# Will this change to a Trainium2 kernel pass its check?

The kernel runs 3 model parts in a row (gemma270, modernb, openelm) on the 8 cores of one Trainium2 chip. It is written with Tile and Bass and kept as a source tree under src/, which a build step joins into one file. The check builds it, runs it in the instruction-level simulator with the race detector on, and compares the outputs with a reference. The source before the change passes.

## The change

~~~diff
--- a/src/common/stream.py
+++ b/src/common/stream.py
@@ -1,3 +1,4 @@
+from src.common.order import after
 START = 6
 ROW = 640
 class Stream:
@@ -8,11 +9,12 @@
         self.count, self.ring = 0, START
         self.held, self.sent = [], []
         self.waiting, self.live = [], {}
-    def aside(self, queue, name, tile, pieces):
+    def aside(self, queue, name, tile, pieces, behind=()):
         sem = self.core.tc.alloc_semaphore(name)
-        with self.core.tc.tile_critical(name=name, done={(sem, 16 * len(pieces)): [tile]}):
+        with self.core.tc.tile_critical(name=name, done={(sem, 16 * len(pieces)): [tile]}) as section:
             for place, src in pieces:
                 queue.dma_start(out=tile[place] if isinstance(place, tuple) else place, in_=src).then_inc(sem, 16)
+        after(self.core, section, *behind)
     def under_way(self, n):
         self.ring = n
     def into(self, tile, pieces):
--- a/src/gemma270/front.py
+++ b/src/gemma270/front.py
@@ -1,9 +1,9 @@
 from src.common.arena import view
-from src.common.hw import ACT
+from src.common.hw import ACT, ALU
 from src.common.matmul import cols
 from src.common.pipe import Pipe
 from src.gemma270.attend import BANK_KEYS
-from src.gemma270.config import A, B, DIM, EPS, GROUPS, HEAD
+from src.gemma270.config import A, B, DIM, EPS, G_A, G_A2, G_KN, GAINS, HEAD
 from src.gemma270.project import norm_tiles
 from src.gemma270.qkv import KeysValues, Queries, go
 TILES = (0, 1, 2), (3, 4)
@@ -45,6 +45,17 @@
             out, src = self.core.tile(name), view(self.banks[2], 4, ROWS)[:, 2 * j : 2 * j + 2, :].rearrange("p s i -> p i s")
             emit = lambda: self.nc.vector.tensor_copy(out[:].rearrange("p (i s) -> p i s", s=2), src)
             self.pipe.dve(emit, writes=[out], banks=[2])
+    def gain_columns(self):
+        out, rows, gains, v = self.banks[7][:, 256 : 256 + GAINS], self.core.tile("gain_rows"), self.core.tile("gains"), self.nc.vector
+        emit = lambda: self.nc.tensor.matmul(out, rows[:], self.ident[0:GAINS, 0:GAINS], start=True, stop=True)
+        self.pipe.pe(emit, reads=[rows, self.ident], banks=[7])
+        self.pipe.dve(lambda: v.tensor_copy(gains[:, 0:GAINS], out), writes=[gains], banks=[7])
+        def scale():
+            for first, count, scale, shift in ((G_A, 10, DIM**0.5, DIM**0.5), (G_KN, 4, HEAD**0.5, 0.0), (G_A2, 30, DIM**0.5, DIM**0.5)):
+                cut = gains[:, first : first + count]
+                done = v.tensor_scalar(cut, cut, scale, shift, ALU.mult, ALU.add)
+            return done
+        self.pipe.dve(scale, reads=[gains], writes=[gains], single=False)
     def fill(self, n):
         self.pipe.fill(self.banks[SPARE], SPARE, n)
     def run(self):
@@ -53,6 +64,7 @@
             for half in range(2):
                 self.turn_tokens(half)
                 self.columns(half, A)
+            self.gain_columns()
             self.fill(1)
             a.square(), a.scale()
             a.add_up()
@@ -64,7 +76,6 @@
             self.fill(2)
             a.norm()
             a.project_keys()
-            go(pipe, "g.go")
             self.angles()
             b.add_up()
             a.key_square(), a.turn()
@@ -72,6 +83,7 @@
             a.project_values()
             a.key_rstd(), a.combine()
             a.key(), a.value()
+            go(pipe, "g.go")
             b.scale(), b.rstd(), b.norm()
             self.fill(3)
             b.project_keys(), b.project_values()
--- a/src/gemma270/stretches.py
+++ b/src/gemma270/stretches.py
@@ -90,13 +90,16 @@
         kv.key_rstd()
         att.place(1, True)
         kv.combine()
-        go(pipe, "g.go2")
         out.project()
         kv.key()
+        go(pipe, "g.go2")
         kv.value()
         q.project(pipe, 0)
-        finish(out, between=lambda: (q.square(pipe, 0), q.project(pipe, 1), q.square(pipe, 1), pipe.fill(sums, 1, 4)))
-    return pipe.anchors, q
+        turns = [step for part in range(2) for step in q.turn(pipe, part)]
+        finish(out, between=lambda: (turns[0](), q.square(pipe, 0), q.project(pipe, 1), q.square(pipe, 1), pipe.fill(sums, 1, 4)))
+        for step in turns[1:]:
+            step()
+    return pipe.anchors
 class WideAttention(Attention):
     def __init__(self, pipe, i, wide, two, mix):
         places = {4: (wide, 0, 0), 3: (two, 0, 4), 2: (wide, 0, 0)}
@@ -185,13 +188,6 @@
         kv.value()
         q.square(pipe, 0)
     return pipe.anchors, q
-def turn_queries(core, q):
-    pipe = Pipe(core, "g1.turnB")
-    q.adopt(pipe)
-    with pipe.section():
-        for part in range(len(q.places)):
-            for step in q.turn(pipe, part):
-                step()
 def behind_a(core, ffn):
     pipe = Pipe(core, "g1.behindA")
     wide, two = pipe.bank(0, [3 * BANK_KEYS]), pipe.bank(4, [2 * BANK_KEYS])
--- a/src/schedule.py
+++ b/src/schedule.py
@@ -47,9 +47,6 @@
         stream.aside(nc.gpsimd, name, *load)
     weights = g_plan.weights(core.ins, 0)
     stream.queue([x, weights[0], turn, *weights[1:3]])
-    consts.gain_columns(core, gains, 0, g_config.GAINS)
-    root = 640.0**0.5
-    scale_gains(core, [(g_config.G_A, 10, root, root), (g_config.G_KN, 4, 16.0, 0.0), (g_config.G_A2, 30, root, root)])
 def late_tables(core):
     consts.gain_columns(core, core.tile("gain_rows2"), g_config.GAINS, 88)
     scale_gains(core, [(m_config.G_A, 24, 768.0**0.5, 0.0), (o_config.G_M, 12, 1536.0**0.5, 0.0), (o_config.G_KN, 1, 8.0, 0.0)])
@@ -57,7 +54,7 @@
     m_load.key_positions(core)
     m_load.to_columns(core)
     m_load.mask(core)
-PAUSE = 11
+PAUSE = 13
 def gemma(core):
     ex = g_qkv.exchange(core, 0)
     end, queries = g_front.front(core)
@@ -65,7 +62,8 @@
         sent = g_qkv.send(core, 0, g, ex)
     ex.close()
     rows = core.tile("gain_rows2")
-    core.stream.aside(core.nc.gpsimd, "late_gains", rows, consts.gain_pieces(rows, g_config.GAINS, m_config.gain_rows(core.ins) + o_config.gain_rows(core.ins)))
+    pieces = consts.gain_pieces(rows, g_config.GAINS, m_config.gain_rows(core.ins) + o_config.gain_rows(core.ins))
+    core.stream.aside(core.nc.gpsimd, "late_gains", rows, pieces, [sent])
     core.stream.under_way(3)
     core.stream.hold(core.tile("g.go"))
     core.stream.queue([*g_plan.weights(core.ins, 0)[3:], *g_plan.weights(core.ins, 1)[:PAUSE]])
@@ -86,7 +84,7 @@
     core.stream.release(*g_plan.gated_weights(0))
     return ffn, ex
 def second_layer(core, before, ex):
-    _, q = stretches.behind_b(core, 1, before)
+    stretches.behind_b(core, 1, before)
     sent = g_qkv.send(core, 1, B, ex)
     ex.close()
     core.stream.hold(core.tile("g.go2"))
@@ -94,7 +92,6 @@
     core.stream.under_way(2)
     core.stream.queue([*m_plan.weights(core.ins), o_plan.cache(core)[0]])
     core.stream.release("g1.w_k", "g1.w_v", "g1.w_q")
-    stretches.turn_queries(core, q)
     a, b = Ffn(core, 1, A), Ffn(core, 1, B)
     stretches.behind_a(core, a)
     core.stream.release("g1.w_o")
~~~

## Review

The change moves gain columns into the front section, moves go calls and folds turn_queries into behind_b. What does schedule.py hold around the changed lines, and in which order do the stages run?

~~~text
$ cat -n src/schedule.py | sed -n '1,80p'
1	from src.common import consts, core as core_module
2	from src.common.arena import Arena, Buf
3	from src.common.exchange import arrived
4	from src.common.hw import BF16, F32
5	from src.common.order import behind
6	from src.common.stream import Stream
7	from src.gemma270 import config as g_config, front as g_front, load as g_load, output as g_output, plan as g_plan, qkv as g_qkv, stretches
8	from src.gemma270.config import A, B
9	from src.gemma270.ffn import Ffn
10	from src.gemma270.last import Last
11	from src.modernb import attend as m_attend, config as m_config, ffn as m_ffn, load as m_load, plan as m_plan, qkv as m_qkv
12	from src.openelm import attend as o_attend, cache as o_cache, config as o_config, ffn as o_ffn, output as o_output, plan as o_plan, project as o_project, qkv as o_qkv
13	STAGES = ["load"] + g_plan.STAGES[:3] + ["late"] + g_plan.STAGES[3:]
14	STAGES += ["o.cache", "m.qkv", "m.att", "m.out", "m.ffn", "o.qkv", "o.att", "o.out", "o.ffn", "end"]
15	def buffers():
16	    shared = [
17	        Buf("tables", [168], F32, "load", "late"),
18	        Buf("gain_rows", [128], BF16, "load", "load", parts=48),
19	        Buf("gain_rows2", [128], BF16, "load", "late", parts=40),
20	        Buf("gains", [88], F32, "load", "end"),
21	        Buf("ident", [128], BF16, "load", "end"),
22	        Buf("ones", [128], BF16, "load", "end"),
23	        Buf("zeros", [512], BF16, "load", "end"),
24	        Buf("head_ones", [128], BF16, "load", "end"),
25	        Buf("turn", [128], BF16, "late", "end"),
26	        Buf("owner", [40], BF16, "late", "end"),
27	        Buf("mine", [8], F32, "load", "end"),
28	        Buf("where", [2], F32, "load", "late"),
29	        Buf("eps", [8], F32, "load", "end"),
30	    ]
31	    return shared + g_plan.buffers() + m_plan.buffers() + o_plan.buffers()
32	def scale_gains(core, parts):
33	    g = core.tile("gains")
34	    for first, count, scale, shift in parts:
35	        consts.affine(core, g[:, first : first + count], g[:, first : first + count], scale, shift)
36	def begin(core):
37	    core.act.want("Exp")
38	    consts.make(core)
39	    core.warm.start(8)
40	    g_load.key_positions(core)
41	    x, turn = g_load.loads(core)
42	    stream, nc = core.stream, core.nc
43	    gains = core.tile("gain_rows")
44	    stream.aside(nc.scalar, "gains", gains, consts.gain_pieces(gains, 0, g_config.gain_rows(core.ins)))
45	    consts.where(core)
46	    for name, load in (("angles", m_load.loads(core)), ("tables", consts.table_load(core)), ("mine", consts.mine_load(core))):
47	        stream.aside(nc.gpsimd, name, *load)
48	    weights = g_plan.weights(core.ins, 0)
49	    stream.queue([x, weights[0], turn, *weights[1:3]])
50	    consts.gain_columns(core, gains, 0, g_config.GAINS)
51	    root = 640.0**0.5
52	    scale_gains(core, [(g_config.G_A, 10, root, root), (g_config.G_KN, 4, 16.0, 0.0), (g_config.G_A2, 30, root, root)])
53	def late_tables(core):
54	    consts.gain_columns(core, core.tile("gain_rows2"), g_config.GAINS, 88)
55	    scale_gains(core, [(m_config.G_A, 24, 768.0**0.5, 0.0), (o_config.G_M, 12, 1536.0**0.5, 0.0), (o_config.G_KN, 1, 8.0, 0.0)])
56	    consts.unpack_tables(core)
57	    m_load.key_positions(core)
58	    m_load.to_columns(core)
59	    m_load.mask(core)
60	PAUSE = 11
61	def gemma(core):
62	    ex = g_qkv.exchange(core, 0)
63	    end, queries = g_front.front(core)
64	    for g in (A, B):
65	        sent = g_qkv.send(core, 0, g, ex)
66	    ex.close()
67	    rows = core.tile("gain_rows2")
68	    core.stream.aside(core.nc.gpsimd, "late_gains", rows, consts.gain_pieces(rows, g_config.GAINS, m_config.gain_rows(core.ins) + o_config.gain_rows(core.ins)))
69	    core.stream.under_way(3)
70	    core.stream.hold(core.tile("g.go"))
71	    core.stream.queue([*g_plan.weights(core.ins, 0)[3:], *g_plan.weights(core.ins, 1)[:PAUSE]])
72	    core.stream.release("g0.w_k", "g0.w_v", "g0.w_q")
73	    with behind(core, *end, sent):
74	        g_load.mask(core)
75	    return second_layer(core, *first_layer(core, queries))
76	def first_layer(core, queries):
77	    stretches.first(core, queries)
78	    end = stretches.attend_b(core)
79	    with behind(core, *end):
80	        late_tables(core)
~~~

The lines showed begin, gemma and late_tables, and that gain_rows is declared in line 18 as living from load to load, while the change reads it inside the front section. The hazards are gain_rows sharing bytes after load, bank 7 columns, the gains tile's order, g.go and PAUSE. The change puts gain_columns into front.py's section, with a matmul to bank 7 columns 256 on and DVE work on gains. Which banks, tiles and sections does front.py use around it?

~~~text
$ cat -n src/gemma270/front.py | sed -n '1,80p'
1	from src.common.arena import view
2	from src.common.hw import ACT
3	from src.common.matmul import cols
4	from src.common.pipe import Pipe
5	from src.gemma270.attend import BANK_KEYS
6	from src.gemma270.config import A, B, DIM, EPS, GROUPS, HEAD
7	from src.gemma270.project import norm_tiles
8	from src.gemma270.qkv import KeysValues, Queries, go
9	TILES = (0, 1, 2), (3, 4)
10	ROWS = 80
11	SPARE = 6
12	class Front:
13	    def __init__(self, core):
14	        self.core, self.nc = core, core.nc
15	        pipe = self.pipe = Pipe(core, "g0.front")
16	        for eps in (DIM * EPS, HEAD * EPS):
17	            core.eps(eps)
18	        self.banks = b = [pipe.bank(i, [BANK_KEYS]) for i in range(8)]
19	        at = lambda i, column=0: (b[i], column, i)
20	        work = lambda g: [core.tile(f"g.work_{x}{g.tag}") for x in "ab"]
21	        self.a = KeysValues(pipe, 0, A, at(3), at(4), at(5), at(3, 64), norm_tiles(core, A.size), work(A))
22	        self.b = KeysValues(pipe, 0, B, at(7), at(6), at(5, 256), at(7, 96), norm_tiles(core, B.size), work(B))
23	        both = [core.tile(f"g.work_{x}Q") for x in "ab"]
24	        self.qa = Queries(core, 0, A, [(b[0], 0)], both)
25	        self.qb = Queries(core, 0, B, [(b[1], 1), (b[2], 2)], both)
26	        self.x_rows, self.turn_rows, self.ident = (core.tile(t) for t in ("g.x_rows", "g.turn_rows", "ident"))
27	    def transposes(self, bank, tile, blocks):
28	        out = view(self.banks[bank], len(blocks), ROWS)
29	        def emit():
30	            for i, block in enumerate(blocks):
31	                done = self.nc.tensor.matmul(out[:, i, :], block, self.ident[0:ROWS, 0:ROWS], start=True, stop=True)
32	            return done
33	        self.pipe.pe(emit, reads=[tile, self.ident], banks=[bank])
34	    def turn_tokens(self, half):
35	        self.transposes(half, self.x_rows, [self.x_rows[:, s, cols(k)] for k in TILES[half] for s in range(2)])
36	    def columns(self, half, g):
37	        tiles, x = TILES[half], self.core.tile("g.x" + g.tag)
38	        src = view(self.banks[half], 2 * len(tiles), ROWS).rearrange("p (k s) i -> p k i s", s=2)[:, :, g.first // 2 : (g.first + g.size) // 2, :]
39	        dst = x[:, tiles[0] : tiles[-1] + 1, :].rearrange("p k (i s) -> p k i s", s=2)
40	        self.pipe.dve(lambda: self.nc.vector.tensor_copy(dst, src), writes=[(x, half)], banks=[half])
41	    def turn_angles(self):
42	        self.transposes(2, self.turn_rows, [self.turn_rows[:, j, s, :] for j in range(2) for s in range(2)])
43	    def angles(self):
44	        for j, name in enumerate(("g.cos", "g.sin")):
45	            out, src = self.core.tile(name), view(self.banks[2], 4, ROWS)[:, 2 * j : 2 * j + 2, :].rearrange("p s i -> p i s")
46	            emit = lambda: self.nc.vector.tensor_copy(out[:].rearrange("p (i s) -> p i s", s=2), src)
47	            self.pipe.dve(emit, writes=[out], banks=[2])
48	    def fill(self, n):
49	        self.pipe.fill(self.banks[SPARE], SPARE, n)
50	    def run(self):
51	        a, b, qa, pipe = self.a, self.b, self.qa, self.pipe
52	        with pipe.section(ACT.Exp):
53	            for half in range(2):
54	                self.turn_tokens(half)
55	                self.columns(half, A)
56	            self.fill(1)
57	            a.square(), a.scale()
58	            a.add_up()
59	            a.rstd()
60	            for half in range(2):
61	                self.columns(half, B)
62	            self.turn_angles()
63	            b.square()
64	            self.fill(2)
65	            a.norm()
66	            a.project_keys()
67	            go(pipe, "g.go")
68	            self.angles()
69	            b.add_up()
70	            a.key_square(), a.turn()
71	            a.key_add_up()
72	            a.project_values()
73	            a.key_rstd(), a.combine()
74	            a.key(), a.value()
75	            b.scale(), b.rstd(), b.norm()
76	            self.fill(3)
77	            b.project_keys(), b.project_values()
78	            b.key_square(), b.turn()
79	            b.key_add_up()
80	            b.key_rstd(), b.combine()
~~~

In the front section, gains is written before a.square, b's sums lie in bank 7 column 0 and b's key sums in bank 7 column 96, and a go is moved behind the key and value writes. How does Pipe in src/common/pipe.py order reads, writes, banks and single across engines?

~~~text
$ cat -n src/common/pipe.py | sed -n '1,80p'
1	from contextlib import contextmanager
2	from src.common.hw import BANK_BYTES, BANK_F32, F32, width
3	from src.common.order import after
4	PE, DVE, ACTE = "pe", "dve", "act"
5	class Pipe:
6	    def __init__(self, core, name):
7	        self.core, self.name = core, name
8	        nc = core.nc
9	        self.engines = {PE: nc.tensor, DVE: nc.vector, ACTE: nc.scalar}
10	        if core.pipe_sems is None:
11	            core.pipe_sems = {e: core.tc.alloc_semaphore(f"pipe_{e}") for e in self.engines}
12	        self.sem = core.pipe_sems
13	        self.count = dict.fromkeys(self.engines, 0)
14	        self.seen = {e: dict.fromkeys(self.engines, 0) for e in self.engines}
15	        self.knew = {}
16	        self.parts = {}
17	        self.bank_users = {}
18	        self.bank_tiles = {}
19	        self.used = {}
20	        self.anchors = []
21	    def bank(self, first, shape, dtype=F32):
22	        tile = self.core.arena.bank(first, shape, dtype)
23	        size = width(dtype)
24	        for n in shape:
25	            size *= n
26	        return self.adopt(tile, range(first, first + -(-size // BANK_BYTES)))
27	    def adopt(self, tile, banks):
28	        for b in banks:
29	            self.bank_tiles.setdefault(b, []).append(tile)
30	        return tile
31	    @contextmanager
32	    def section(self, func=None, behind=()):
33	        core, done = self.core, {}
34	        with core.tc.tile_critical(name=self.name, done=done) as section:
35	            if func is not None:
36	                core.act.enter(section, func)
37	            yield
38	            for tile, steps in self.used.values():
39	                for e, n in steps.items():
40	                    done.setdefault((self.sem[e], n), []).append(tile)
41	            for e, n in self.count.items():
42	                if n:
43	                    done.setdefault((self.sem[e], n), [])
44	        after(core, section, *behind)
45	        nc = core.nc
46	        self.anchors = [nc.tensor.nop(), nc.vector.nop(), nc.scalar.nop()]
47	        for x in self.anchors:
48	            after(core, x, section)
49	    def cells(self, item):
50	        tile, part = item if isinstance(item, tuple) else (item, None)
51	        mine = self.parts.setdefault(id(tile), {})
52	        cell = mine.setdefault(part, [None, {}])
53	        return tile, cell, list(mine.values()) if part is None else [cell] + ([mine[None]] if None in mine else [])
54	    def needs(self, e, reads, writes, banks):
55	        out = {}
56	        def want(f, n):
57	            if n > self.seen[e][f]:
58	                out[f] = max(out.get(f, 0), n)
59	        for x in reads:
60	            for writer, _ in self.cells(x)[2]:
61	                if writer and (writer[0] != e or e != PE):
62	                    want(*writer)
63	        for x in writes:
64	            for writer, readers in self.cells(x)[2]:
65	                for f, n in [*([writer] if writer else []), *readers.items()]:
66	                    if f != e or e != PE:
67	                        want(f, n)
68	        for b in banks:
69	            for f, n in self.bank_users.get(b, {}).items():
70	                if f != e:
71	                    want(f, n)
72	        covered = lambda f, n: any(g != f and self.knew[g, m].get(f, 0) >= n for g, m in out.items())
73	        return {f: n for f, n in out.items() if not covered(f, n)}
74	    def step(self, e, emit, reads=(), writes=(), banks=(), single=True):
75	        engine = self.engines[e]
76	        needs = sorted(self.needs(e, reads, writes, banks).items())
77	        for f, n in needs:
78	            for g, m in {**self.knew[f, n], f: n}.items():
79	                self.seen[e][g] = max(self.seen[e][g], m)
80	        carried = needs.pop() if needs and single and e != PE else None
~~~

Pipe.needs in pipe.py takes waits solely from declared reads, writes and banks, with a same-engine wait for DVE and ACT too, and tile completion comes from used. Hazard: readers of gains that do not declare it. The Front constructor builds KeysValues and Queries with bank places, and go is called with a pipe and a tile name. How do KeysValues and go in src/gemma270/qkv.py read gains, use banks and write g.go?

~~~text
$ cat -n src/gemma270/qkv.py | sed -n '1,80p'
1	from src.common import rope
2	from src.common.arena import view
3	from src.common.exchange import Exchange
4	from src.common.hw import ACT, ALU, F32, P
5	from src.common.matmul import chain, cols, project
6	from src.gemma270.config import DIM_TILES, EPS, G_A, G_KN, G_QN, GROUPS, HEAD
7	from src.gemma270.project import Norm
8	def gain_pair(core, first, i):
9	    return core.gain(first + 2 * i), core.gain(first + 2 * i + 1)
10	def exchange(core, i):
11	    return Exchange(core, [core.tile(f"g{i}.{t}{g.tag}") for g in GROUPS for t in ("keys", "vals")], 4)
12	def go(pipe, name):
13	    flag = pipe.core.tile(name)
14	    pipe.dve(lambda: pipe.core.nc.vector.memset(flag[:], 0.0), writes=[flag])
15	class KeysValues(Norm):
16	    def __init__(self, pipe, i, g, sums, key, value, key_sums, tiles, work=None):
17	        super().__init__(pipe, g, sums, tiles)
18	        core, s, n = self.core, f"g{i}.", g.size
19	        self.first_gain = G_A + 5 * i
20	        self.x, self.h, self.k, self.v = (core.tile(t + g.tag) for t in ("g.x", s + "h", s + "k", s + "v"))
21	        self.weights = core.stream[s + "w_k"], core.stream[s + "w_v"]
22	        self.key_view, self.key_bank = view(key[0], 2, n, start=key[1]), key[2]
23	        self.value_view, self.value_bank = value[0][0:n, value[1] : value[1] + HEAD], value[2]
24	        self.key_sum_view, self.key_sum_bank = key_sums[0][:, key_sums[1] : key_sums[1] + n], key_sums[2]
25	        self.tables = core.tile("g.cos"), core.tile("g.sin")
26	        self.key_gains = gain_pair(core, G_KN, i)
27	        self.a, self.b = work or [core.tmp("work_b", [P, 2, n], F32) for _ in range(2)]
28	    def square(self):
29	        self.squares(self.x[:], reads=[self.x])
30	    def scale(self):
31	        self.times(self.z[:], self.z, self.x[:], self.first_gain, reads=[self.x])
32	    def rstd(self):
33	        self.factors()
34	    def norm(self):
35	        self.scaled(self.h)
36	    def project_keys(self):
37	        def emit():
38	            for e in range(2):
39	                done = project(self.core, self.key_view[:, e, :], self.weights[0], cols(e), self.h, DIM_TILES)
40	            return done
41	        self.pipe.pe(emit, reads=[self.h, self.weights[0]], banks=[self.key_bank])
42	    def project_values(self):
43	        emit = lambda: chain(self.core, self.value_view, [(self.h[:, d, :], self.weights[1][:, d, :]) for d in range(DIM_TILES)])
44	        self.pipe.pe(emit, reads=[self.h, self.weights[1]], banks=[self.value_bank])
45	    def project(self):
46	        self.project_keys(), self.project_values()
47	    def key_square(self):
48	        sq = self.sq[:, 0:2, :]
49	        self.pipe.act(lambda: self.nc.scalar.activation(sq, self.key_view, ACT.Square), writes=[self.sq], banks=[self.key_bank])
50	    def key_add_up(self):
51	        def emit():
52	            for e in range(2):
53	                done = self.nc.tensor.matmul(self.key_sum_view, self.ones[:], self.sq[:, e, :], start=e == 0, stop=e == 1)
54	            return done
55	        self.pipe.pe(emit, reads=[self.sq, self.ones], banks=[self.key_sum_bank])
56	    def key_rstd(self):
57	        act, eps = self.nc.scalar, self.core.eps(HEAD * EPS)
58	        self.pipe.act(lambda: act.activation(self.log[:], self.key_sum_view, ACT.Ln, bias=eps), reads=[self.core.tile("eps")], writes=[self.log], banks=[self.key_sum_bank])
59	        self.pipe.act(lambda: act.activation(self.r[:], self.log[:], ACT.Exp, scale=-0.5), reads=[self.log], writes=[self.r])
60	    def turn(self):
61	        x, (cos, sin) = self.key_view, (t[:, self.g.cols] for t in self.tables)
62	        half = lambda t: lambda e: t[:, e, :]
63	        emit = lambda: rope.turned_pair(self.nc.vector, half(self.a), half(self.b), half(x), *self.key_gains, cos, sin)
64	        self.pipe.dve(emit, reads=[*self.tables, self.gains], writes=[self.a, self.b], banks=[self.key_bank], single=False)
65	    def combine(self):
66	        def emit():
67	            for e, op in enumerate((ALU.subtract, ALU.add)):
68	                done = self.nc.vector.tensor_tensor(self.a[:, e, :], self.a[:, e, :], self.b[:, e, :], op)
69	            return done
70	        self.pipe.dve(emit, reads=[self.a, self.b], writes=[self.a], single=False)
71	    def key(self):
72	        emit = lambda: self.nc.vector.tensor_tensor(self.k[:], self.a[:], self.r[:].unsqueeze(1).to_broadcast([P, 2, self.g.size]), ALU.mult)
73	        self.pipe.dve(emit, reads=[self.a, self.r], writes=[self.k])
74	    def value(self):
75	        self.pipe.act(lambda: self.nc.scalar.copy(self.v[:], self.value_view), writes=[self.v], banks=[self.value_bank])
76	def send(core, i, g, ex):
77	    s = f"g{i}."
78	    k, v, all_keys, all_vals = (core.tile(s + t + g.tag) for t in ("k", "v", "keys", "vals"))
79	    ex.gather(all_keys[:].rearrange("p r e n -> p r (e n)"), k[:].rearrange("p e n -> p (e n)"), "R p f -> S p R f", all_keys)
80	    return ex.gather(all_vals[:], v[:], "R (j i) e -> S (R i) j e", all_vals, i=16)
~~~

The first eighty lines of src/gemma270/qkv.py do not reach Queries; its turn, square and project may lie further on. What do the lines from 81 on print about their tiles, banks and work buffers?

~~~text
$ cat -n src/gemma270/qkv.py | sed -n '81,160p'
81	class Queries:
82	    def __init__(self, core, i, g, places, work=None):
83	        s = f"g{i}."
84	        self.core, self.g, self.places, self.heads, self.work = core, g, places, 4 // len(places), work
85	        self.h, self.q, self.sq = (core.tile(s + t + g.tag) for t in ("h", "q", "qsq"))
86	        self.weight, self.tables, self.gains = core.stream[s + "w_q"], (core.tile("g.cos"), core.tile("g.sin")), gain_pair(core, G_QN, i)
87	    def view(self, j):
88	        return self.places[j][0][:, 0 : self.heads * 2 * self.g.size].rearrange("p (h e n) -> p h e n", h=self.heads, e=2)
89	    def rows(self, t, j, e):
90	        return t[:, e, :, j * self.heads : (j + 1) * self.heads, :].rearrange("p b h q -> p h b q")
91	    def adopt(self, pipe):
92	        for tile, bank in self.places:
93	            pipe.adopt(tile, [bank])
94	    def project(self, pipe, j, heads=None):
95	        def emit():
96	            for a in heads or range(self.heads):
97	                for e in range(2):
98	                    done = project(self.core, self.view(j)[:, a, e, :], self.weight, cols(2 * (j * self.heads + a) + e), self.h, DIM_TILES)
99	            return done
100	        pipe.pe(emit, reads=[self.h, self.weight], banks=[self.places[j][1]])
101	    def square(self, pipe, j):
102	        def emit():
103	            for e in range(2):
104	                done = self.core.nc.scalar.activation(self.rows(self.sq, j, e), self.view(j)[:, :, e, :].rearrange("p h (b q) -> p h b q", q=32), ACT.Square)
105	            return done
106	        pipe.act(emit, writes=[(self.sq, j)], banks=[self.places[j][1]], single=False)
107	    def turn(self, pipe, j):
108	        v, x, bank, n, heads = self.core.nc.vector, self.view(j), self.places[j][1], self.g.size, self.heads
109	        tables, gains, reads = (t[:, self.g.cols] for t in self.tables), self.gains, [*self.tables, self.core.tile("gains")]
110	        cos, sin = (t.unsqueeze(1).to_broadcast([P, heads, n]) for t in tables)
111	        if self.work:
112	            tiles = self.work
113	            a, b = (t[:, 0 : heads * 2 * n].rearrange("p (h e n) -> p h e n", h=heads, e=2) for t in tiles)
114	        else:
115	            tiles = a, b = [self.core.tmp(t, [P, heads, 2, n], F32) for t in ("work_a", "work_b")]
116	        def products(out, tile, swap, table):
117	            def emit():
118	                for e in range(2):
119	                    f = 1 - e if swap else e
120	                    done = v.scalar_tensor_tensor(out[:, :, e, :], x[:, :, f, :], gains[f], table, ALU.mult, ALU.mult)
121	                return done
122	            pipe.dve(emit, reads=reads, writes=[tile], banks=[bank], single=False)
123	        def combine():
124	            def emit():
125	                for e, op in enumerate((ALU.subtract, ALU.add)):
126	                    split = lambda t: t[:, :, e, :].rearrange("p h (b q) -> p h b q", q=32)
127	                    done = v.tensor_tensor(self.rows(self.q, j, e), split(a), split(b), op)
128	                return done
129	            pipe.dve(emit, reads=tiles, writes=[(self.q, j)], single=False)
130	        return [lambda: products(a, tiles[0], False, cos), lambda: products(b, tiles[1], True, sin), combine]
131	    def guests(self, pipe, parts):
132	        self.adopt(pipe)
133	        return [step for j in parts for step in self.turn(pipe, j)]
~~~

Line 18 of schedule.py gives gain_rows the stages load to load, and the front is one of g_plan.STAGES. schedule.py imports Arena and Buf from src/common/arena.py, which places the buffers by stage. How does it assign offsets to gain_rows and later buffers?

~~~text
$ cat -n src/common/arena.py | sed -n '1,80p'
1	from src.common.hw import BANK_BYTES, BANK_F32, BF16, F32, P, width
2	SBUF_BYTES = 207 * 1024
3	SCRATCH_BYTES = 30 * 1024
4	class Buf:
5	    def __init__(self, name, shape, dtype, first, last, parts=P):
6	        self.name, self.shape, self.dtype, self.first, self.last, self.parts = name, list(shape), dtype, first, last, parts
7	        size = width(dtype)
8	        for n in shape:
9	            size *= n
10	        self.bytes = -(-size // 32) * 32
11	        self.offset = None
12	def lay_out(bufs, stages):
13	    order = {s: i for i, s in enumerate(stages)}
14	    top, done = 0, []
15	    for b in sorted(bufs, key=lambda b: -b.bytes):
16	        lo, hi = order[b.first], order[b.last]
17	        assert lo <= hi, b.name
18	        near = sorted((d for d in done if order[d.first] <= hi and order[d.last] >= lo), key=lambda d: d.offset)
19	        at = 0
20	        for d in near:
21	            if at + b.bytes <= d.offset:
22	                break
23	            at = max(at, d.offset + d.bytes)
24	        b.offset = at
25	        done.append(b)
26	        top = max(top, at + b.bytes)
27	    return top
28	class Arena:
29	    def __init__(self, tc, stack, bufs, stages):
30	        self.bufs = {b.name: b for b in bufs}
31	        assert len(self.bufs) == len(bufs)
32	        self.fixed = lay_out(bufs, stages)
33	        self.ring_bytes = (SBUF_BYTES - SCRATCH_BYTES - self.fixed) // 64 * 64
34	        assert self.ring_bytes > 0
35	        self.sbuf = stack.enter_context(tc.sbuf_pool(name="arena", bufs=1))
36	        self.psum = stack.enter_context(tc.psum_pool(name="banks", bufs=1))
37	        self.at = 0
38	        self.count = 0
39	        self.tiles = {}
40	    def tile(self, name):
41	        if name not in self.tiles:
42	            b = self.bufs[name]
43	            self.tiles[name] = self.sbuf.tile([b.parts, *b.shape], b.dtype, name=f"a_{b.name}", tag=f"a_{b.name}", offset=b.offset)
44	        return self.tiles[name]
45	    def chunk(self, name, shape, dtype=BF16, parts=P):
46	        at, self.at = self.last_chunk = self.next_chunk(shape, dtype)
47	        return self.sbuf.tile([parts, *shape], dtype, name=f"w_{name}", tag=f"w_{name}", offset=self.fixed + at)
48	    def next_chunk(self, shape, dtype=BF16):
49	        size = width(dtype)
50	        for n in shape:
51	            size *= n
52	        size = -(-size // 64) * 64
53	        at = self.at if self.at + size <= self.ring_bytes else 0
54	        return at, at + size
55	    def bank(self, first, shape, dtype=F32, parts=P):
56	        size = width(dtype)
57	        for n in shape:
58	            size *= n
59	        banks = -(-size // BANK_BYTES)
60	        assert first + banks <= 8
61	        self.count += 1
62	        whole = self.psum.tile([P, banks * BANK_F32 * 4 // width(dtype)], dtype, name=f"b{first}_{self.count}", tag=f"b{first}_{self.count}", offset=first * BANK_BYTES)
63	        return whole
64	def view(tile, *dims, parts=P, start=0):
65	    n = 1
66	    for d in dims:
67	        n *= d
68	    flat = tile[0:parts, start : start + n]
69	    if len(dims) == 1:
70	        return flat
71	    names = "abcd"[: len(dims)]
72	    return flat.rearrange(f"p ({' '.join(names)}) -> p {' '.join(names)}", **dict(zip(names, dims)))
~~~

KeysValues.turn and Queries.turn in the printed lines declare gains, and lay_out places buffers by descending bytes with overlap allowed for disjoint stages. Hazard: gain_rows ends at load. Which buffers does src/gemma270/plan.py declare, with which bytes and stages?

~~~text
$ cat -n src/gemma270/plan.py | sed -n '1,80p'
1	from src.common.arena import Buf
2	from src.common.hw import BF16, F32, I32
3	from src.common.stream import rows_of
4	from src.gemma270.config import A, DIM_TILES, GROUPS, HIDDEN_TILES, LAYERS, TOKENS
5	STAGES = ["g0.front", "g0.first", "g0.attendB", "g0.ffnA", "g0.behindA", "g0.ffnB", "g1.behindB", "g1.behindA", "g1.ffnB", "g1.postB"]
6	ATTEND = [("g0.first", "g0.attendB"), ("g1.behindB", "g1.behindA")]
7	HOME = [("g0.first", "g0.behindA"), ("g1.behindB", "g1.behindA")]
8	MADE = [("g0.front", "g0.front"), ("g0.behindA", "g1.behindB")]
9	FFN = [("g0.ffnA", "g0.ffnB"), ("g1.behindA", "g1.ffnB")]
10	NEXT = dict(zip(STAGES, STAGES[1:]))
11	def buffers():
12	    n = TOKENS
13	    b = [
14	        Buf("g.x_rows", [2, 640], BF16, "load", "g0.front", parts=80),
15	        Buf("g.turn_rows", [2, 2, 128], BF16, "load", "g0.front", parts=80),
16	        Buf("g.cos", [n], F32, "load", "g1.behindA"),
17	        Buf("g.sin", [n], F32, "load", "g1.behindA"),
18	        Buf("g.key_pos", [256], I32, "load", "g0.front"),
19	        Buf("g.mask", [256], BF16, "load", "g1.behindA"),
20	        *(Buf(name, [1], F32, "load", "end") for name in ("g.go", "g.go2")),
21	        Buf("g.last_sq", [DIM_TILES, 64], BF16, "g1.ffnB", "g1.postB"),
22	        Buf("g.last_z", [DIM_TILES, 64], F32, "g1.ffnB", "g1.postB"),
23	        Buf("g.last_old", [DIM_TILES, 64], F32, "g1.ffnB", "g1.postB"),
24	        Buf("g.last_log", [64], F32, "g1.ffnB", "g1.postB"),
25	        Buf("g.last_r", [64], F32, "g1.ffnB", "g1.postB"),
26	        *(Buf(f"g.work_{x}Q", [512], F32, "g0.front", "g0.first") for x in "ab"),
27	    ]
28	    for g in GROUPS:
29	        b += [Buf(f"g.work_{x}{g.tag}", [2, g.size], F32, "g0.front", "g0.front") for x in "ab"]
30	        b.append(Buf("g.x" + g.tag, [DIM_TILES, g.size], F32, "load", "m.qkv"))
31	        b.append(Buf("g.y" + g.tag, [DIM_TILES, g.size], BF16, "m.qkv", "m.qkv"))
32	        b.append(Buf("g.y_rows" + g.tag, [2, 640], BF16, "m.qkv", "end", parts=g.size // 2))
33	    for i in range(LAYERS):
34	        for k, g in enumerate(GROUPS):
35	            s, t, m = f"g{i}.", g.tag, g.size
36	            made, att, home, ffn = MADE[i][k], ATTEND[i][k], HOME[i][k], FFN[i][k]
37	            b += [
38	                Buf(s + "h" + t, [DIM_TILES, m], BF16, made, made),
39	                Buf(s + "k" + t, [2, m], BF16, made, home),
40	                Buf(s + "v" + t, [256], BF16, made, home, parts=m),
41	                Buf(s + "q" + t, [2, g.blocks, 4, 32], BF16, made, home),
42	                Buf(s + "qsq" + t, [2, g.blocks, 4, 32], BF16, made, home),
43	                Buf(s + "rq" + t, [g.blocks], F32, att, home),
44	                Buf(s + "keys" + t, [8, 2, m], BF16, "g0.ffnA" if i else "load", "g1.postB" if i else "g0.attendB"),
45	                Buf(s + "vals" + t, [g.key_tiles, 256], BF16, "g0.ffnA" if i else "load", "g1.postB" if i else "g0.attendB"),
46	                Buf(s + "mix" + t, [2, 4, m], BF16, att, home),
47	                Buf(s + "h2" + t, [DIM_TILES, m], BF16, home, ffn),
48	                Buf(s + "r2" + t, [m], F32, home, ffn),
49	                Buf(s + "eps2" + t, [m], F32, home, "m.qkv" if i else NEXT[ffn]),
50	                Buf(s + "hid" + t, [HIDDEN_TILES, m], BF16, ffn, NEXT[ffn]),
51	            ]
52	    return b
53	def weights(ins, i):
54	    w = lambda name: ins[f"gemma270_{name}"][i]
55	    s = f"g{i}."
56	    loads = [
57	        (s + "w_k", rows_of(w("w_k"), 5), [5, 256]),
58	        (s + "w_v", rows_of(w("w_v"), 5), [5, 256]),
59	        (s + "w_q", rows_of(w("w_q"), 5), [5, 1024]),
60	        (s + "w_o", rows_of(w("w_o"), 8), [8, 640]),
61	    ]
62	    for c in range(4):
63	        cols = slice(512 * c, 512 * c + 512)
64	        loads.append((f"{s}w_gate{c}", rows_of(w("w_gate")[:, cols], 5), [5, 512]))
65	        loads.append((f"{s}w_up{c}", rows_of(w("w_up")[:, cols], 5), [5, 512]))
66	        loads.append((f"{s}w_down{c}", rows_of(w("w_down")[cols, :], 4), [4, 640]))
67	    return loads
68	def gated_weights(i):
69	    return [f"g{i}.w_{kind}{c}" for c in range(4) for kind in ("gate", "up", "down")]
~~~

Buffer sizes in plan.py depend on constants of the config file. Hazard: gain_rows bytes reused in the front. Which values do GROUPS, sizes, TOKENS and HIDDEN_TILES have in src/gemma270/config.py?

~~~text
$ grep -rnE . src/gemma270/config.py
1:LAYERS = 2
2:DIM_TILES = 5
3:DIM = 640
4:HEADS = 4
5:HEAD = 256
6:HIDDEN_TILES = 16
7:EPS = 1e-6
8:TOKENS = 160
9:class Group:
10:    def __init__(self, tag, first, size, hidden_step, **banks):
11:        self.tag, self.first, self.size = tag, first, size
12:        self.cols = slice(first, first + size)
13:        self.blocks = size // 32
14:        self.first_block = first // 32
15:        self.key_tiles = size // 16
16:        self.hidden_step = hidden_step
17:        self.out_bank, self.sum_bank, self.query_banks = banks["out"], banks["sums"], banks["queries"]
18:A = Group("A", 0, 64, 4, out=3, sums=3, queries=(6,))
19:B = Group("B", 64, 96, 2, out=2, sums=1, queries=(6, 2))
20:GROUPS = (A, B)
21:HIDDEN_BANKS = (0, 1, 7)
22:KEY_BANK, VALUE_BANK = 4, 5
23:G_A, G_QN, G_KN, G_A2, G_M, G_M2 = 0, 10, 14, 18, 28, 38
24:def gain_row(ins, name, first, count):
25:    return ins[f"gemma270_{name}"].rearrange("l (k p) -> (l k) p", p=128), first, count, 1
26:def gain_rows(ins):
27:    names = ("g_a", G_A, 10), ("g_qn", G_QN, 4), ("g_kn", G_KN, 4), ("g_a2", G_A2, 10), ("g_m", G_M, 10), ("g_m2", G_M2, 10)
28:    return [gain_row(ins, *x) for x in names]
29:GAINS = 48
~~~

Sizes now give gain_rows offset 8704: load buffers below it are g0.keysB and g0.valsB (3072 each) and g.x_rows (2560). g.work_aQ (2048, front to first) sits at 8704 as well. What does docs/ say of overlapping offsets?

~~~text
$ grep -rnE 'offset=|overlap|releas|deadlock|stale|evict' docs
(library or docs, not printed)
~~~

The front source was printed up to line 80, where b.key_rstd and b.combine stand; Queries.turn for qa, which writes the g.work_aQ tile that lies on gain_rows, was not in those lines. Which steps follow in src/gemma270/front.py, and is qa.turn among them?

~~~text
$ cat -n src/gemma270/front.py | sed -n '80,110p'
80	            b.key_rstd(), b.combine()
81	            b.key(), b.value()
82	            qa.project(pipe, 0)
83	            for step in qa.turn(pipe, 0):
84	                step()
85	            qa.square(pipe, 0)
86	            self.qb.project(pipe, 0)
87	            self.qb.project(pipe, 1)
88	        return pipe.anchors, self.qb
89	def front(core):
90	    return Front(core).run()
~~~

front.py lines 82 to 84 run qa.turn in the front, so g.work_aQ at 8704 is written in the very section that reads gain_rows. That the two tiles share bytes follows from the sizes; what the new tile waits on, its allocation or its first write, is not yet read. The search of docs/ named docs/SKILL.md line 167, which mentions offset. Which file does the whole of line 167 name for the rule on shared bytes?

~~~text
$ cat -n docs/SKILL.md | sed -n '167,167p'
(library or docs, not printed)
~~~

Line 167 of docs/SKILL.md speaks of running out of memory though tiles are never live together, and of offset as the remedy. It points to programming-models/02-tile.md, with a section on tile offsets. What do its lines say of offset, and of using the older tile after the newer was allocated?

~~~text
$ grep -rnE 'offset=|[Tt]ile offsets|placed tile|later tile|older tile|earlier tile|(deadlock|Deadlock).*tile' docs/trainium-docs/programming-models/02-tile.md
(library or docs, not printed)
~~~

02-tile.md line 48 says a tile's first write waits until tiles written earlier on its bytes had their last use. With gain_rows and g.work_aQ both at 8704, both used in g0.front, the section likely waits on itself. The scratch tiles of core.tmp remain open.

## Verdict

1. The change moves the read of gain_rows from begin into the g0.front section (front.gain_columns), but schedule.py line 18 still ends gain_rows at load.
2. lay_out puts larger buffers first: g0.keysB (8*2*96*2 = 3072) at 0, g0.valsB (6*256*2 = 3072) at 3072, g.x_rows (2*640*2 = 2560) at 6144, g.work_aQ (512*4 = 2048, front to first) at 8704. gain_rows (128*2 = 256) does not see g.work_aQ, so it gets 8704 too.
3. Before, the transpose in begin was the last use of gain_rows, ahead of the section. Now the section reads gain_rows and writes g.work_aQ in qa.turn (front.py lines 82-84). Pipe semaphores order the DVE copy after the matmul, and qa.turn follows on DVE, so the bytes themselves are not raced.
4. Tile makes the first write of g.work_aQ wait for the last use of gain_rows (02-tile.md line 48). Both lie in one tile_critical, so the section likely waits for a release that waits for the section: a cycle. This weighs most.
5. Closed: KeysValues.turn and Queries.turn declare gains (qkv.py lines 64 and 109), and bank 7 is tracked by Pipe.
6. Open: core.tmp slots of q.turn inside behind_b (qkv.py line 115), which could close a similar cycle, and the moved go, PAUSE 13 and late_gains order, whose ring offsets were not worked out.

Forecast: deadlock.

## The check

~~~text
tile_stack_gemma270_modernb_openelm.py: 47 modules, 2430 lines
E   concourse.bass_interp.DeadlockException: Deadlock detected!
E   Tile a_g0.r2A_654 (needed by I-5705, InstRemoteWaitInc from src/common/pipe.py:34) is waiting for a slot of tag 'a_g0.r2A' (without tag= or offset=, a tile's tag is its name) of pool 'arena' (bufs=1); live tiles on the bytes of that tag's free slots: a_g0.hB_223.
E   Tile rstd_652 (needed by I-5692, InstRemoteWaitInc from src/common/pipe.py:34) is waiting for a slot of tag 'rstd' (without tag= or offset=, a tile's tag is its name) of pool 'scratch' (bufs=2); all of that tag's slots are held by rstd_206, rstd_219.
E   Tile sq_649 (needed by I-5694, InstRemoteWaitInc from src/common/pipe.py:34) is waiting for a slot of tag 'sq' (without tag= or offset=, a tile's tag is its name) of pool 'scratch' (bufs=2); all of that tag's slots are held by sq_203, sq_216.
E   Tile rstd_ln_651 (needed by I-5704, InstRemoteWaitInc from src/common/pipe.py:34) is waiting for a slot of tag 'rstd_ln' (without tag= or offset=, a tile's tag is its name) of pool 'scratch' (bufs=2); all of that tag's slots are held by rstd_ln_205, rstd_ln_218.
E   Tile b6_13_639 (needed by I-5689, InstRemoteWaitInc from src/common/pipe.py:34) is waiting for a slot of tag 'b6_13' (without tag= or offset=, a tile's tag is its name) of pool 'banks' (bufs=1); live tiles on the bytes of that tag's free slots: b6_8_201.
E   Tile a_g0.eps2A_655 (needed by I-5711, InstRemoteWaitInc from src/common/pipe.py:34) is waiting for a slot of tag 'a_g0.eps2A' (without tag= or offset=, a tile's tag is its name) of pool 'arena' (bufs=1); live tiles on the bytes of that tag's free slots: a_g.work_aB_220, a_g0.hB_223.
E   Tile b5_12_638 (needed by I-5698, InstRemoteWaitInc from src/common/pipe.py:34) is waiting for a slot of tag 'b5_12' (without tag= or offset=, a tile's tag is its name) of pool 'banks' (bufs=1); live tiles on the bytes of that tag's free slots: b5_7_200.
E   Tile b3_10_636 (needed by I-5691, InstRemoteWaitInc from src/common/pipe.py:34) is waiting for a slot of tag 'b3_10' (without tag= or offset=, a tile's tag is its name) of pool 'banks' (bufs=1); live tiles on the bytes of that tag's free slots: b3_5_198.
E   Tile a_g0.h2A_653 (needed by I-5710, InstRemoteWaitInc from src/common/pipe.py:34) is waiting for a slot of tag 'a_g0.h2A' (without tag= or offset=, a tile's tag is its name) of pool 'arena' (bufs=1); live tiles on the bytes of that tag's free slots: a_g0.hB_223.
E   Tile b0_14_640 (needed by I-5685, InstRemoteWaitInc from src/common/pipe.py:34) is waiting for a slot of tag 'b0_14' (without tag= or offset=, a tile's tag is its name) of pool 'banks' (bufs=1); live tiles on the bytes of that tag's free slots: b0_2_195.
E   Tile b4_11_637 (needed by I-5672, InstRemoteWaitInc from src/common/pipe.py:34) is waiting for a slot of tag 'b4_11' (without tag= or offset=, a tile's tag is its name) of pool 'banks' (bufs=1); live tiles on the bytes of that tag's free slots: b4_6_199.
E   Tile work_a_650 (needed by I-5708, InstRemoteWaitInc from src/common/pipe.py:34) is waiting for a slot of tag 'work_a' (without tag= or offset=, a tile's tag is its name) of pool 'scratch' (bufs=2); all of that tag's slots are held by work_a_204, work_a_217.
E   Tile g_rows_873 (needed by I-5723, InstRemoteWaitInc from src/common/pipe.py:34) is waiting for a slot of tag 'g_rows' (without tag= or offset=, a tile's tag is its name) of pool 'scratch' (bufs=1); all of that tag's slots are held by g_rows_658.
E   Tile turned_867 (needed by I-5734, InstRemoteWaitInc from src/common/pipe.py:34) is waiting for a slot of tag 'turned' (without tag= or offset=, a tile's tag is its name) of pool 'scratch' (bufs=2); all of that tag's slots are held by turned_644, turned_645.
E   Tile a_g0.rqB_869 (needed by I-5726, InstRemoteWaitInc from src/common/pipe.py:34) is waiting for a slot of tag 'a_g0.rqB' (without tag= or offset=, a tile's tag is its name) of pool 'arena' (bufs=1); live tiles on the bytes of that tag's free slots: a_g.work_aB_220.
E   Tile probs_865 (needed by I-5725, InstRemoteWaitInc from src/common/pipe.py:34) is waiting for a slot of tag 'probs' (without tag= or offset=, a tile's tag is its name) of pool 'scratch' (bufs=2); all of that tag's slots are held by probs_642, probs_643.
E   Tile a_g0.mixB_870 (needed by I-5738, InstRemoteWaitInc from src/common/pipe.py:34) is waiting for a slot of tag 'a_g0.mixB' (without tag= or offset=, a tile's tag is its name) of pool 'arena' (bufs=1); live tiles on the bytes of that tag's free slots: a_g0.qA_228, a_g0.qsqA_229.
E   Tile a_g1.h2B_2342 (needed by I-6020, InstRemoteWaitInc from src/common/pipe.py:34) is waiting for a slot of tag 'a_g1.h2B' (without tag= or offset=, a tile's tag is its name) of pool 'arena' (bufs=1); live tiles on the bytes of that tag's free slots: a_g0.vA_213, a_g0.vB_225.
E   Tile a_g.last_log_2875 (needed by I-6060, InstRemoteWaitInc from src/common/pipe.py:34) is waiting for a slot of tag 'a_g.last_log' (without tag= or offset=, a tile's tag is its name) of pool 'arena' (bufs=1); live tiles on the bytes of that tag's free slots: a_g.work_bA_208.
E   Tile a_g.last_z_2873 (needed by I-6067, InstRemoteWaitInc from src/common/pipe.py:34) is waiting for a slot of tag 'a_g.last_z' (without tag= or offset=, a tile's tag is its name) of pool 'arena' (bufs=1); live tiles on the bytes of that tag's free slots: a_g.cos_214, a_g.sin_215.
E   Tile a_m.k_3257 (needed by I-6137, InstRemoteWaitInc from src/common/pipe.py:34) is waiting for a slot of tag 'a_m.k' (without tag= or offset=, a tile's tag is its name) of pool 'arena' (bufs=1); live tiles on the bytes of that tag's free slots: a_g.last_sq_2872.
E   Tile w_g1.w_up1_619 (needed by I-5656, InstRemoteWaitInc from src/common/stream.py:25) is waiting for a slot of tag 'w_g1.w_up1' (without tag= or offset=, a tile's tag is its name) of pool 'arena' (bufs=1); live tiles on the bytes of that tag's free slots: w_g0.w_k_164, w_g0.w_v_174.
E   Tile w_g1.w_down1_624 (needed by I-5661, InstRemoteWaitInc from src/common/stream.py:25) is waiting for a slot of tag 'w_g1.w_down1' (without tag= or offset=, a tile's tag is its name) of pool 'arena' (bufs=1); live tiles on the bytes of that tag's free slots: w_g0.w_q_179.
E   Tile w_g1.w_gate2_629 (needed by I-5666, InstRemoteWaitInc from src/common/stream.py:25) is waiting for a slot of tag 'w_g1.w_gate2' (without tag= or offset=, a tile's tag is its name) of pool 'arena' (bufs=1); live tiles on the bytes of that tag's free slots: w_g0.w_q_179.
E   Tile w_g1.w_up2_1597 (needed by I-5828, InstRemoteWaitInc from src/common/stream.py:25) is waiting for a slot of tag 'w_g1.w_up2' (without tag= or offset=, a tile's tag is its name) of pool 'arena' (bufs=1); live tiles on the bytes of that tag's free slots: w_g0.w_o_512.
E   Tile w_g1.w_down2_1602 (needed by I-5833, InstRemoteWaitInc from src/common/stream.py:25) is waiting for a slot of tag 'w_g1.w_down2' (without tag=
~~~

## Finding the cause

The check reports a build deadlock in which the first section waits for front tiles such as a_g0.hB_223 and b6_8_201, so the front section likely never finished. The printed part names neither gain_rows nor g.work_aQ. Does check.log name them, or g.go?

~~~text
$ grep -rnE 'gain_rows|work_aQ|work_bQ|g\.go|cycle|g0\.front|stuck|late_gains' check.log
13927:Core 0 deadlocked waiting for tile slot a_g.work_aQ_226 (space=SB, bytes=262144, tag=Some("a_g.work_aQ_arena_95")) in instruction I-5534
14780:I-135: ACT DMACopy out=[sym_ap(a_gain_rows_132)] in=[sym_ap(gemma270_g_a)] queue=qActDynamicHW mode=Copy oob_is_err=True cce_op=AluOpType.bypass single_packet=False ant_dge_precooked=True  update:S[gains]+=16 layer=timed_kernel
14781:I-136: ACT DMACopy out=[sym_ap(a_gain_rows_132)] in=[sym_ap(gemma270_g_qn)] queue=qActDynamicHW mode=Copy oob_is_err=True cce_op=AluOpType.bypass single_packet=False ant_dge_precooked=True  update:S[gains]+=16 layer=timed_kernel
14782:I-137: ACT DMACopy out=[sym_ap(a_gain_rows_132)] in=[sym_ap(gemma270_g_kn)] queue=qActDynamicHW mode=Copy oob_is_err=True cce_op=AluOpType.bypass single_packet=False ant_dge_precooked=True  update:S[gains]+=16 layer=timed_kernel
14783:I-138: ACT DMACopy out=[sym_ap(a_gain_rows_132)] in=[sym_ap(gemma270_g_a2)] queue=qActDynamicHW mode=Copy oob_is_err=True cce_op=AluOpType.bypass single_packet=False ant_dge_precooked=True  update:S[gains]+=16 layer=timed_kernel
14784:I-139: ACT DMACopy out=[sym_ap(a_gain_rows_132)] in=[sym_ap(gemma270_g_m)] queue=qActDynamicHW mode=Copy oob_is_err=True cce_op=AluOpType.bypass single_packet=False ant_dge_precooked=True  update:S[gains]+=16 layer=timed_kernel
14785:I-140: ACT DMACopy out=[sym_ap(a_gain_rows_132)] in=[sym_ap(gemma270_g_m2)] queue=qActDynamicHW mode=Copy oob_is_err=True cce_op=AluOpType.bypass single_packet=False ant_dge_precooked=True  update:S[gains]+=16 layer=timed_kernel
14827:I-246:  PE Matmult out=[sym_ap(b7_9_202)] in=[sym_ap(a_ident_108), sym_ap(a_gain_rows_132)] start_tensor_calc=True stop_tensor_calc=True tile_size=(64, 128) tile_position=(0, 0)  update:S[pipe_pe]++1 layer=timed_kernel
14897:I-317: DVE Memset out=[sym_ap(a_g.go_316)] mode=Const constant=0  update:S[pipe_dve]++1 layer=timed_kernel
14980:I-400: DVE TensorScalarPtr out=[sym_ap(a_g.work_aQ_226)] in=[sym_ap(b0_2_195), sym_ap(a_gains_209), sym_ap(a_g.cos_214)] op0=AluOpType.mult reverse0=False op1=AluOpType.mult reverse1=False apply_transpose=False is_tensor_scalar_addr=False is_scalar_tensor_tensor=True is_tensor_tensor_scan=False negate_second_outp
14981:I-401: DVE TensorScalarPtr out=[sym_ap(a_g.work_aQ_226)] in=[sym_ap(b0_2_195), sym_ap(a_gains_209), sym_ap(a_g.cos_214)] op0=AluOpType.mult reverse0=False op1=AluOpType.mult reverse1=False apply_transpose=False is_tensor_scalar_addr=False is_scalar_tensor_tensor=True is_tensor_tensor_scan=False negate_second_outp
14982:I-402: DVE TensorScalarPtr out=[sym_ap(a_g.work_bQ_227)] in=[sym_ap(b0_2_195), sym_ap(a_gains_209), sym_ap(a_g.sin_215)] op0=AluOpType.mult reverse0=False op1=AluOpType.mult reverse1=False apply_transpose=False is_tensor_scalar_addr=False is_scalar_tensor_tensor=True is_tensor_tensor_scan=False negate_second_outp
[cut]
~~~

check.log line 13927 names the slot of a_g.work_aQ_226 as one that is waited for, and lines 14827 and 14980 show gain_rows read and g.work_aQ written in the g0.front section, so that cause stands. Left open was core.tmp: how many slots per tag does it give?

~~~text
$ grep -rnE '\btmp\(|def tmp|scratch' src
src/modernb/norm.py:10:        self.c, self.z, self.sq = core.tmp("work_b", SHAPE, F32), core.tmp("work_a", SHAPE, F32), core.tmp("sq", SHAPE, BF16)
src/modernb/norm.py:11:        self.log, self.r = core.tmp("rstd_ln", [P, TOKENS], F32), core.tmp("rstd", [P, TOKENS], F32)
src/modernb/attend.py:18:        self.p = [core.tmp("probs", [P, 512], BF16) for _ in range(2)]
src/modernb/attend.py:19:        self.pt = [core.tmp("turned", [P, KEY_TILES, P], BF16) for _ in range(2)]
src/modernb/attend.py:20:        self.stats = core.tmp("m_stats", [P, 3, PAIRS], F32, 1)
src/modernb/qkv.py:17:        self.raw = core.tmp("m_raw", [P, DIM_TILES, TOKENS], BF16)
src/modernb/qkv.py:52:        self.a, self.b = [core.tmp("m_a", PART, F32, 2) for _ in range(2)], [core.tmp("m_b", PART, F32, 2) for _ in range(2)]
src/schedule.py:148:    scratch = stack.enter_context(tc.sbuf_pool(name="scratch", bufs=2))
src/schedule.py:149:    core = core_module.Core(tc, ins, outs, arena, scratch)
src/common/core.py:4:    def __init__(self, tc, ins, outs, arena, scratch):
src/common/core.py:5:        self.tc, self.nc, self.ins, self.outs, self.arena, self.scratch = tc, tc.nc, ins, outs, arena, scratch
src/common/core.py:13:    def tmp(self, tag, shape, dtype, bufs=2):
src/common/core.py:14:        return self.scratch.tile(list(shape), dtype, name=tag, tag=tag, bufs=bufs)
src/common/gated.py:21:        self.acts = [core.tmp("act", [P, most, n], BF16) for _ in range(2)]
src/common/gated.py:22:        self.gates = [core.tmp("gate", [P, most, n], F32) for _ in range(2)] if r is not None else []
src/common/softmax.py:4:    tops = core.tmp("tops", [P, 4], F32, 3)
src/common/softmax.py:12:    shift = core.tmp("shift", [P, 1], F32, 3)[0:rows]
src/common/softmax.py:23:    totals = core.tmp("totals", [P, 4], F32, 3)
src/common/softmax.py:24:    inv = core.tmp("inv", [P, 1], F32, 3)
src/common/norms.py:9:    log = core.tmp("rstd_ln", [P, size], F32, bufs)
src/common/norms.py:11:        out = core.tmp(tag, [P, size], F32, bufs)
src/common/norms.py:20:    sq = core.tmp(tag, [P, *shape], BF16)
src/common/norms.py:29:    z = core.tmp("work_a", [P, *shape], F32)
src/gemma270/project.py:13:    return core.tmp("sq", shape, BF16), core.tmp("work_a", shape, F32), core.tmp("rstd_ln", [P, n], F32), core.tmp("rstd", [P, n], F32)
src/gemma270/project.py:92:    z = core.tmp("work_a", shape, F32)
src/gemma270/attend.py:14:        self.p = [core.tmp("probs", [P, 1280], BF16) for _ in range(2)]
src/gemma270/attend.py:15:        self.pt = [core.tmp("turned", [P, 10, P], BF16) for _ in range(2)]
src/gemma270/attend.py:16:        self.stats = core.tmp("g_stats", [P, g.blocks, 8], F32)
src/gemma270/attend.py:36:        sums, log, eps = tile[:, at : at + n], core.tmp("g_rows", [P, n], F32, 1), core.eps(HEAD * EPS)
src/gemma270/qkv.py:27:        self.a, self.b = work or [core.tmp("work_b", [P, 2, n], F32) for _ in range(2)]
src/gemma270/qkv.py:115:            tiles = a, b = [self.core.tmp(t, [P, heads, 2, n], F32) for t in ("work_a", "work_b")]
src/openelm/project.py:22:    t = core.tmp("o_scaled2", shape, F32)
src/openelm/attend.py:24:    turn = core.tmp("o_turn", [P, ROWS], BF16)
src/openelm/attend.py:27:    own = core.tmp("o_own", [P, SEQS], BF16)
src/openelm/qkv.py:36:    raw = core.tmp("o_raw", [P, 24], F32)
src/openelm/qkv.py:45:    x = core.tmp("o_normed", [P, 24], BF16)
src/openelm/qkv.py:49:    t = core.tmp("o_turned", [P, 24], F32)
~~~

The log shows I-5534 waiting for g.work_aQ's slot. Whether the tile that holds the slot is gain_rows is not in those lines. What does check.log print around line 13927 about the slot?

~~~text
$ cat -n check.log | sed -n '13924,13932p'
13924	Core 0 deadlocked waiting for tile slot g_stats_1932 (space=SB, bytes=12288, tag=Some("g_stats_scratch_101")) in instruction I-5889
13925	Core 0 deadlocked waiting for tile slot a_g1.kB_1940 (space=SB, bytes=49152, tag=Some("a_g1.kB_arena_95")) in instruction I-5908
13926	Core 0 deadlocked waiting for tile slot a_g1.mixA_1934 (space=SB, bytes=131072, tag=Some("a_g1.mixA_arena_95")) in instruction I-5897
13927	Core 0 deadlocked waiting for tile slot a_g.work_aQ_226 (space=SB, bytes=262144, tag=Some("a_g.work_aQ_arena_95")) in instruction I-5534
13928	Core 0 deadlocked waiting for tile slot b7_15_641 (space=PSUM, bytes=262144, tag=Some("b7_15_banks_98")) in instruction I-5688
13929	Core 0 deadlocked waiting for tile slot a_m.key_pos_1054 (space=SB, bytes=262144, tag=Some("a_m.key_pos_arena_95")) in instruction I-1055
13930	Core 0 deadlocked waiting for tile slot a_g.last_r_2876 (space=SB, bytes=32768, tag=Some("a_g.last_r_arena_95")) in instruction I-6105
13931	Core 0 deadlocked waiting for tile slot a_g1.hidA_2324 (space=SB, bytes=262144, tag=Some("a_g1.hidA_arena_95")) in instruction I-6034
~~~

core.tmp gives two slots per tag by default, and Queries.turn takes work_a and work_b from it where work is None. Line 13927 has I-5534 wait for the slot of g.work_aQ. Which work_a or work_b tiles wait, and in which instructions?

~~~text
$ grep -rnE 'Found sink|deadlocked waiting for tile slot work_[ab]|[Tt]ile work_[ab]_[0-9]+ \(needed|holder|blocked by|^critical_[0-9]+_[^ ]*inner' check.log
13884:Core 0 deadlocked waiting for tile slot work_a_650 (space=SB, bytes=262144, tag=Some("work_a_scratch_101")) in instruction I-5708
13917:Core 0 deadlocked waiting for tile slot work_b_1620 (space=SB, bytes=262144, tag=Some("work_b_scratch_101")) in instruction I-5855
(709 lines in all)
~~~

Whether two turns in g1.behindB would hold more work_a and work_b slots than the two that core.tmp gives decides whether a second cycle waits behind the first. Which work_a and work_b tiles do the instructions in check.log write?

~~~text
$ grep -rnE 'RemoteWaitInc .*out=\[sym_ap\(work_[ab]_' check.log
(not printed)
~~~

The waits show work_a_650 and work_b_1620 alone, so these printed lines do not decide on the four work_a and four work_b tiles that behind_b would take. Which sections of the source take norm_tiles, KeysValues, Queries or turn, and does any hold more than two tiles of one tag?

~~~text
$ grep -rnE 'norm_tiles\(|KeysValues\(|Queries\(|\.turn\(pipe|guests\(|Pipe\(core|Last\(' src/gemma270
src/gemma270/stretches.py:19:    pipe = Pipe(core, "g0.first")
src/gemma270/stretches.py:22:    out = Output(pipe, 0, A, (y, 0, 3), (two, 0, 5), norm_tiles(core, A.size))
src/gemma270/stretches.py:37:        for step in [step for part in range(2) for step in queries.turn(pipe, part)]:
src/gemma270/stretches.py:45:    pipe = Pipe(core, f"g{i}.behindB")
src/gemma270/stretches.py:48:    tiles = norm_tiles(core, B.size)
src/gemma270/stretches.py:50:    kv = KeysValues(pipe, i, B, (sums, 128, 1), (one, 0, 4), (ffn.bank, 0, 2), (sums, 256, 1), tiles)
src/gemma270/stretches.py:51:    out = Output(pipe, i, A, (y, 0, 3), (two, 0, 5), norm_tiles(core, A.size))
src/gemma270/stretches.py:52:    q = Queries(core, i, B, [(mix, 6), (one, 4)])
src/gemma270/stretches.py:98:        turns = [step for part in range(2) for step in q.turn(pipe, part)]
src/gemma270/stretches.py:142:    pipe = Pipe(core, "g0.attendB")
src/gemma270/stretches.py:149:    pipe = Pipe(core, "g0.behindA")
src/gemma270/stretches.py:151:    tiles = norm_tiles(core, A.size)
src/gemma270/stretches.py:153:    out = Output(pipe, 0, B, (y, 0, 2), (sums, 0, 7), norm_tiles(core, B.size))
src/gemma270/stretches.py:154:    kv = KeysValues(pipe, 1, A, (kv_sums, 0, 1), (key, 0, 4), (value, 0, 5), (kv_sums, 128, 1), tiles)
src/gemma270/stretches.py:155:    q = Queries(core, 1, A, [(ffn.bank, 3)])
src/gemma270/stretches.py:192:    pipe = Pipe(core, "g1.behindA")
src/gemma270/stretches.py:196:    out = Output(pipe, 1, B, (wide, 1024, 2), (two, 800, 5), norm_tiles(core, B.size))
src/gemma270/last.py:36:    def guests(self, ffn):
src/gemma270/project.py:11:def norm_tiles(core, n):
src/gemma270/front.py:15:        pipe = self.pipe = Pipe(core, "g0.front")
src/gemma270/front.py:21:        self.a = KeysValues(pipe, 0, A, at(3), at(4), at(5), at(3, 64), norm_tiles(core, A.size), work(A))
src/gemma270/front.py:22:        self.b = KeysValues(pipe, 0, B, at(7), at(6), at(5, 256), at(7, 96), norm_tiles(core, B.size), work(B))
src/gemma270/front.py:24:        self.qa = Queries(core, 0, A, [(b[0], 0)], both)
src/gemma270/front.py:25:        self.qb = Queries(core, 0, B, [(b[1], 1), (b[2], 2)], both)
src/gemma270/front.py:95:            for step in qa.turn(pipe, 0):
src/gemma270/ffn.py:21:            gated.run(guests(pipe) if guests else ())
src/gemma270/qkv.py:15:class KeysValues(Norm):
src/gemma270/qkv.py:131:    def guests(self, pipe, parts):
src/gemma270/qkv.py:133:        return [step for j in parts for step in self.turn(pipe, j)]
~~~

With gain_rows kept to the front stage and own work tiles for the queries in g1.behindB, does the build find an order and do the outputs agree?

Two sections wait on themselves. In g0.front, gain_rows (ended at load by schedule.py line 18) lies at 8704 with g.work_aQ; the section reads it through the new gain_columns (check.log line 14827) and later writes g.work_aQ (line 14980), whose slot needs its release. In g1.behindB, q.turn for two parts, moved there by the change, takes work_a and work_b from core.tmp (qkv.py line 115). That gives two slots a tag, already held by the two norm_tiles sets and by the two KeysValues work_b tiles of the same section, so the tiles of the two turns likely wait for tiles in use by their own section. Before, turn_queries took them in a section of its own.

~~~diff
--- a/src/gemma270/plan.py
+++ b/src/gemma270/plan.py
@@ -49,6 +49,7 @@
                 Buf(s + "eps2" + t, [m], F32, home, "m.qkv" if i else NEXT[ffn]),
                 Buf(s + "hid" + t, [HIDDEN_TILES, m], BF16, ffn, NEXT[ffn]),
             ]
+    b += [Buf(f"g.work_{x}R", [384], F32, "g1.behindB", "g1.behindB") for x in "ab"]
     return b
 def weights(ins, i):
     w = lambda name: ins[f"gemma270_{name}"][i]
--- a/src/gemma270/stretches.py
+++ b/src/gemma270/stretches.py
@@ -49,7 +49,7 @@
     res = ffn.residual(pipe, (sums, 0, 1), tiles)
     kv = KeysValues(pipe, i, B, (sums, 128, 1), (one, 0, 4), (ffn.bank, 0, 2), (sums, 256, 1), tiles)
     out = Output(pipe, i, A, (y, 0, 3), (two, 0, 5), norm_tiles(core, A.size))
-    q = Queries(core, i, B, [(mix, 6), (one, 4)])
+    q = Queries(core, i, B, [(mix, 6), (one, 4)], [core.tile(f"g.work_{x}R") for x in "ab"])
     with pipe.section(ACT.Exp):
         res.square()
         att.rows()
--- a/src/schedule.py
+++ b/src/schedule.py
@@ -15,7 +15,7 @@
 def buffers():
     shared = [
         Buf("tables", [168], F32, "load", "late"),
-        Buf("gain_rows", [128], BF16, "load", "load", parts=48),
+        Buf("gain_rows", [128], BF16, "load", "g0.front", parts=48),
         Buf("gain_rows2", [128], BF16, "load", "late", parts=40),
         Buf("gains", [88], F32, "load", "end"),
         Buf("ident", [128], BF16, "load", "end"),
~~~

The build likely finds an order, since the front reads gain_rows at bytes of its own and the queries of g1.behindB write two work tiles of 384 values each instead of waiting for scratch slots. The run then likely passes, with the outputs equal to the reference within the tolerance.

~~~text
tile_stack_gemma270_modernb_openelm.py: 47 modules, 2431 lines
Relative error of output 0 in the simulator: 5.278e-03
Relative error of output 1 in the simulator: 6.068e-03
Relative error of output 2 in the simulator: 6.617e-03
1 passed
~~~

The fix was run again with one part left out at a time (lines of the changed kernel):
- src/gemma270/plan.py:52: needed; without it: E   KeyError: 'g.work_aR'
- src/gemma270/stretches.py:52: needed; without it: E   concourse.bass_interp.DeadlockException: Deadlock detected!
- src/schedule.py:18: needed; without it: E   concourse.bass_interp.DeadlockException: Deadlock detected!

## Why

The changed kernel deadlocks at the build through two faults. In front.py, gain_columns reads gain_rows inside section g0.front, while schedule.py line 18 still ends that buffer at load; it therefore lies at offset 8704 with g.work_aQ, which qa.turn writes later in that section. Line 13927 of check.log shows that slot awaited. In stretches.py, behind_b now runs q.turn for two parts, taking work_a and work_b from core.tmp, whose two slots per tag the section's own tiles already take. Both repairs together passed; leaving out the longer stage, or the work tiles in stretches.py, gave a deadlock again. In these runs, reading gain_rows, or turning these queries, inside a section whose other tiles needed the same bytes or slots failed; doing so outside it, or on separate bytes, held.

Read before the verdict: src/schedule.py:1-80, src/gemma270/front.py:1-80, src/common/pipe.py:1-80, src/gemma270/qkv.py:1-80, src/gemma270/qkv.py:81-160, src/common/arena.py:1-80, src/gemma270/plan.py:1-80, src/gemma270/front.py:80-110, docs/SKILL.md:167-167.
